# Will this change to a Trainium2 kernel pass its check?

The kernel runs 3 model parts in a row (falcon3, mt5d, qwen306) on the 8 cores of one Trainium2 chip. It is written with Tile and Bass and kept as a source tree under src/, which a build step joins into one file. The check builds it, runs it in the instruction-level simulator with the race detector on, and compares the outputs with a reference. The source before the change passes.

## The change

~~~diff
--- a/src/mt5d/cross.py
+++ b/src/mt5d/cross.py
@@ -13,7 +13,7 @@
     at, tokens = part(i)
     bank = k.bank[(0, 1, 2, 7)[i]][:, 0:24 * n * len(tiles)]
     x = p.x[:, at, tokens]
-    y0 = p.y0_all[:, core:core + n, :].rearrange("p r (i n) -> p i r n", i=6)[:, at]
+    y0 = p.h_all[:, core:core + n, :].rearrange("p r (i n) -> p i r n", i=6)[:, at]
     k.V.wait(full)
     x_in = k.V.up(k.dve.tensor_tensor(x.rearrange("p i (r n) -> p i r n", n=24), bank.rearrange("p (i r n) -> p i r n", r=n, n=24), y0, ALU.add))
     k.A.wait(x_in)
--- a/src/mt5d/ffn.py
+++ b/src/mt5d/ffn.py
@@ -1,8 +1,8 @@
 from src.common import norms
-from src.common.kernel import ACT, ALU
+from src.common.kernel import ACT, ALU, ds
 from src.common.tokens import pairs
-from src.mt5d import out
-from src.mt5d.config import DIM, HALVES
+from src.mt5d import out, qkv
+from src.mt5d.config import DIM, OWN
 def gain(k, n):
     return k.c.col("mt5d_g_m").unsqueeze(3).to_broadcast([128, 3, 2, n])
 def first(k, behind):
@@ -39,52 +39,43 @@
                              skip_group_check=True)
     k.V.wait(k.P.up(mm))
     return k.V.up(k.dve.scalar_tensor_tensor(p.next[:], p.l_x[:], c.core[:], o[:, 0:96].rearrange("p (i n) -> p i n", i=6), ALU.mult, ALU.add))
-def stream(k, banks, column, row):
-    p, c, sq = k.m, k.c, []
-    for u, bank in enumerate(banks):
-        b, at = k.bank[bank], slice(2 * u, 2 * u + 2)
-        k.V.wait(k.P.up(out.product(k, out.side_by_side(b, 192, 2 * u), p.wco, p.mix_all[1], (2 * u, 2 * u + 1), 0, 192)))
-        x_in = k.V.up(k.dve.tensor_tensor(p.x[:, at, :], b[:, 0:384].rearrange("p (i n) -> p i n", i=2), p.x[:, at, :], ALU.add))
-        k.A.wait(x_in)
-        for m in range(2):
-            h_in = k.act.activation(p.h[:, 2 * u + m, :], p.x[:, 2 * u + m, :], ACT.Copy, scale=c.col("mt5d_g_m")[:, u, m:m + 1])
-        p.h_in = k.A.up(h_in)
-        k.G.wait(x_in)
-        sq.append(k.G.up(k.pool.tensor_tensor(p.sq[:, at, :], p.x[:, at, :], p.x[:, at, :], ALU.mult)))
-    col, row = k.bank[column], k.bank[row]
-    k.P.wait(*sq)
-    for t, (lo, n) in enumerate(HALVES):
-        for j in range(6):
-            mm = k.pe.matmul(col[0:n, t:t + 1], p.sq[:, j, lo:lo + n], c.ones[:, 0:1], start=t == 0 and j == 0, stop=j == 5, skip_group_check=True)
-    full = k.P.up(mm)
-    r = [p.small[0:n, 17 + t:18 + t] for t, (_, n) in enumerate(HALVES)]
-    ready = [norms.power(k, r[t], col[0:n, t:t + 1], DIM, full)[1] for t, (_, n) in enumerate(HALVES)]
-    for t, (lo, n) in enumerate(HALVES):
-        k.V.wait(ready[t])
-        diag = k.V.up(k.dve.tensor_scalar(p.diag[0:n, t, 0:n], c.ident_f[0:n, 0:n], r[t], None, ALU.mult))
-    k.P.wait(diag)
-    for t, (lo, n) in enumerate(HALVES):
-        mm = k.pe.matmul(row[:, lo:lo + n], c.ones_f[0:n, :], p.diag[0:n, t, 0:n], start=True, stop=True, skip_group_check=True)
-    k.A.wait(k.P.up(mm))
-    p.r_in = k.A.up(k.act.copy(p.inv[:], row[:, 0:192]))
+def own_tokens(k):
+    p, at = k.m, ds(k.rank * OWN, OWN)
+    k.pool.tensor_copy(p.o_mix[:], p.mix_all[1][:, 0:6, at])
+    return k.G.up(k.pool.tensor_copy(p.o_x[:], p.x[:, :, at]))
+def own(k, banks, after):
+    p, c = k.m, k.c
+    a, col, row = (k.bank[i] for i in banks)
+    split = "p (r m) n -> p r m n"
+    k.P.wait(after)
+    k.V.wait(k.P.up(out.product(k, out.side_by_side(a, OWN), p.wco, p.o_mix, range(6), 0, OWN)), after)
+    x_in = k.V.up(k.dve.tensor_tensor(p.o_x[:], a[:, 0:144].rearrange("p (i n) -> p i n", i=6), p.o_x[:], ALU.add))
+    k.A.wait(x_in)
+    sq = k.A.up(k.act.activation(p.o_sq[:], p.o_x[:], ACT.Square))
+    k.V.wait(x_in)
+    k.V.up(k.dve.tensor_tensor(p.o_g[:].rearrange(split, m=2), p.o_x[:].rearrange(split, m=2), gain(k, OWN), ALU.mult))
+    k.P.wait(sq)
+    for i in range(6):
+        mm = k.pe.matmul(col[0:OWN, 0:1], p.o_sq[:, i, :], c.ones[:, 0:1], start=i == 0, stop=i == 5)
+    r = p.small[0:OWN, 16:17]
+    _, ready = norms.power(k, r, col[0:OWN, 0:1], DIM, k.P.up(mm))
+    k.V.wait(ready)
+    k.P.wait(k.V.up(k.dve.tensor_scalar(p.diag[:], c.ident_f[0:OWN, 0:OWN], r, None, ALU.mult)))
+    k.V.wait(k.P.up(k.pe.matmul(row[:, 0:OWN], c.ones_f[0:OWN, :], p.diag[:], start=True, stop=True)))
+    k.V.up(k.dve.tensor_tensor(p.o_h[:], p.o_g[:], row[:, 0:OWN].unsqueeze(1).to_broadcast([128, 6, OWN]), ALU.mult))
 def products(k, m):
-    p, b = k.m, k.bank[m]
-    k.P.wait(p.h_in)
+    p = k.m
     for i, w in enumerate((p.gate, p.up)):
-        for j in range(6):
-            mm = k.pe.matmul(b[:, 192 * i:192 * i + 192], w[:, j, 128 * m:128 * m + 128], p.h[:, j, :], start=i == 0 and j == 0, stop=j == 5,
-                             skip_group_check=True)
-    return k.P.up(mm)
+        full = qkv.product(k, w[:, :, 128 * m:128 * m + 128], k.bank[m], 192 * i)
+    return full
 def rest(k, full, banks):
     p, acts = k.m, []
-    wide = p.inv[:].unsqueeze(1).to_broadcast([128, 2, 192])
     for m in range(2):
-        k.V.wait(full[m], p.r_in)
-        k.A.wait(k.V.up(k.dve.tensor_tensor(p.g[m][:], k.bank[m][:, 0:384].rearrange("p (i n) -> p i n", i=2), wide, ALU.mult)))
-        acts.append(k.A.up(k.act.activation(p.act[m][:], p.g[m][:, 0, :], ACT.Gelu_apprx_tanh)))
+        k.A.wait(full[m])
+        acts.append(k.A.up(k.act.activation(p.act[m][:], k.bank[m][:, 0:192], ACT.Gelu_apprx_tanh)))
     for m in range(2):
         k.V.wait(acts[m])
-        hid = k.V.up(k.dve.tensor_tensor(p.hid[:, m, :], p.act[m][:], p.g[m][:, 1, :], ALU.mult))
+        hid = k.V.up(k.dve.tensor_tensor(p.hid[:, m, :], p.act[m][:], k.bank[m][:, 192:384], ALU.mult))
     k.P.wait(hid)
     for u, bank in enumerate(banks):
         b = k.bank[bank]
@@ -92,12 +83,12 @@
             for j in range(2):
                 mm = k.pe.matmul(b[:, 192 * (i % 2):192 * (i % 2) + 192], p.down[:, j, pairs(i)], p.hid[:, j, :],
                                  start=i % 2 == 0 and j == 0, stop=j == 1, skip_group_check=True)
-        k.V.wait(k.P.up(mm))
+        full = k.P.up(mm)
+        line, copy = (k.V, k.dve.tensor_copy) if u == 1 else (k.A, k.act.copy)
+        line.wait(full)
         for i in range(2):
-            x = p.x[:, 2 * u + i, :].rearrange("p (s n) -> p s n", s=8)
-            src = b[:, 192 * i:192 * i + 192].rearrange("p (s n) -> p s n", s=8)
-            part = k.dve.scalar_tensor_tensor(p.part[:, :, 2 * u + i, :], x, k.c.core[:], src, ALU.mult, ALU.add)
-        k.V.up(part)
+            part = copy(p.part[:, :, 2 * u + i, :], b[:, 192 * i:192 * i + 192].rearrange("p (s n) -> p s n", s=8))
+        line.up(part)
 def send_next(k):
     k.x.gather(k.m.next_in[:], k.m.next[:].rearrange("p i n -> p (i n)"), "R p f -> S p R f")
 def send(k):
--- a/src/mt5d/plan.py
+++ b/src/mt5d/plan.py
@@ -3,15 +3,15 @@
 class Plan:
     def __init__(self, a):
         self.w_in = {}
-        C = a.region("C", 16)
-        self.mem = C.take("m_mem", [128, 5, 768], BF16, (F_FRONT, F_WO2))
-        self.memT = C.take("m_memT", [128, 6, 640], BF16, (F_FRONT, F_WO2))
+        A = a.region("A", 24, 15)
+        self.mem = A.take("m_mem", [128, 5, 768], BF16, (F_FFN, M_QKV))
+        self.memT = A.take("m_memT", [128, 6, 640], BF16, (F_DOWN, M_QKV))
         A = a.region("A", 0, 24)
         self.wo = A.take("m_wo", [128, 6, 768], BF16, (F_FFN, M_CROSS))
         self.wco = A.take("m_wco", [128, 6, 768], BF16, (M_QKV, M_FFN))
-        self.x = A.take("m_x", [128, 6, 192], F32, (M_MID, Q_FFN))
+        self.x = A.take("m_x", [128, 6, 192], F32, (M_MID, M_FFN))
         self.sq = a.region("A", 45.75).take("m_sq", [128, 6, 192], BF16, (M_MID, M_FFN))
-        self.h = a.region("E", 8).take("m_h", [128, 6, 192], BF16, (M_MID, Q_FFN))
+        self.h = a.region("E", 8).take("m_h", [128, 6, 192], BF16, (M_MID, M_CROSS))
         D = a.region("D")
         for n in ("wck", "wcv", "wq", "wk", "wv", "wcq"):
             setattr(self, n, D.take("m_" + n, [128, 6, 128], BF16, (F_FRONT, M_CROSS)))
@@ -21,7 +21,7 @@
         self.gate = B.take("m_gate", [128, 6, 256], BF16, (F_FFN2, Q_FFN))
         self.up = B.take("m_up", [128, 6, 256], BF16, (F_FFN2, Q_FFN))
         self.down = B.take("m_down", [128, 2, 768], BF16, (F_FFN2, Q_FFN))
-        self.y0_all = B.take("m_y0_all", [128, 8, 144], BF16, (M_QKV, M_CROSS))
+        self.h_all = B.take("m_h_all", [128, 8, 144], BF16, (M_QKV, Q_FFN))
         self.r_all = B.take("m_r_all", [128, 8, 24], F32, (M_QKV, M_FFN))
         self.mix_all = [t.take(f"m_mix_all{i}", [128, 8, 192], BF16, (M_SELF, M_FFN)) for i, t in enumerate((B, D))]
         self.part_in = B.take("m_part_in", [128, 8, 144], BF16, (M_FFN, Q_OUT))
@@ -34,8 +34,11 @@
         self.l_r, self.l_g = (B.take("m_l_" + n, [128, w], F32, (M_FFN, M_FFN)) for n, w in (("r", 16), ("g", 64)))
         self.l_act = B.take("m_l_act", [128, 32], F32, (M_FFN, M_FFN))
         self.l_hid = B.take("m_l_hid", [128, 2, 16], BF16, (M_FFN, M_FFN))
-        self.g = [B.take(f"m_g{i}", [128, 2, 192], F32, (M_FFN, Q_FFN)) for i in range(2)]
         self.act = [B.take(f"m_act{i}", [128, 192], F32, (M_FFN, Q_FFN)) for i in range(2)]
+        self.o_mix = B.take("m_o_mix", [128, 6, 24], BF16, (M_FFN, M_FFN))
+        self.o_x, self.o_g = (B.take("m_o_" + n, [128, 6, 24], F32, (M_CROSS, Q_OUT)) for n in "xg")
+        self.o_sq, self.o_h = (B.take("m_o_" + n, [128, 6, 24], BF16, (M_FFN, Q_FFN)) for n in ("sq", "h"))
+        self.diag = B.take("m_diag", [24, 24], F32, (M_FFN, Q_FFN))
         S = a.region("S", 4, 4)
         live = (F_DOWN2, Q_FFN)
         self.y0 = S.take("m_y0", [128, 6, 24], BF16, live)
@@ -55,7 +58,6 @@
         self.cp = [S.take(f"m_cp{g}", [128, 640], BF16, (M_CROSS, M_CROSS)) for g in range(3)]
         self.cpT = [S.take(f"m_cpT{g}", [128, 5, 128], BF16, (M_CROSS, M_CROSS)) for g in range(3)]
         S = a.region("S", 16, 5)
-        self.diag = S.take("m_diag", [128, 2, 128], F32, (M_FFN, M_OUT))
         self.y1T = S.take("m_y1T", [128, 6, 24], BF16, (M_OUT, Q_OUT))
         self.y1r = S.take("m_y1r", [24, 768], BF16, (M_OUT, Q_OUT))
 
--- a/src/mt5d/qkv.py
+++ b/src/mt5d/qkv.py
@@ -7,14 +7,14 @@
         split = w[:].rearrange("p (r m) n -> p r m n", m=2)
         k.V.wait(*p.w_in[n])
         p.w_in[n] = [k.V.up(k.dve.tensor_tensor(split, split, k.c.col(gain).unsqueeze(3).to_broadcast([128, 3, 2, 128]), ALU.mult))]
-def send(k):
-    k.x.gather(k.m.y0_all[:], k.m.y0[:].rearrange("p i n -> p (i n)"), "R p f -> S p R f")
+def send(k, own):
+    k.x.gather(k.m.h_all[:], own[:].rearrange("p i n -> p (i n)"), "R p f -> S p R f")
 def send_factors(k):
     k.x.gather(k.m.r_all[:], k.m.r[:], "R p f -> S p R f")
 def product(k, w, b, at=0):
     p = k.m
     for j in range(6):
-        mm = k.pe.matmul(b[:, at:at + 192].rearrange("p (r n) -> p r n", r=8), w[:, j, :], p.y0_all[:, :, 24 * j:24 * j + 24],
+        mm = k.pe.matmul(b[:, at:at + 192].rearrange("p (r n) -> p r n", r=8), w[:, j, :], p.h_all[:, :, 24 * j:24 * j + 24],
                          start=at == 0 and j == 0, stop=j == 5, skip_group_check=True)
     return k.P.up(mm)
 def factored(k, out, b, n, full):
--- a/src/mt5d/reduce.py
+++ b/src/mt5d/reduce.py
@@ -1,10 +1,11 @@
 from src.common.arena import BF16
+from src.common.kernel import ALU
 from src.common.products import added
 def run(k, banks):
     p, c = k.m, k.c
     b = k.bank[banks[0]]
     k.V.wait(added(k, b[:, 0:144], lambda s: p.part_in[:, s, :]))
-    total = k.V.up(k.dve.tensor_copy(p.y1T[:], b[:, 0:144].rearrange("p (i n) -> p i n", i=6)))
+    total = k.V.up(k.dve.tensor_tensor(p.y1T[:], b[:, 0:144].rearrange("p (i n) -> p i n", i=6), p.o_x[:], ALU.add))
     b = k.bank[banks[1]].bitcast(BF16)
     k.P.wait(total)
     for i in range(6):
--- a/src/schedule.py
+++ b/src/schedule.py
@@ -27,7 +27,7 @@
         k.sp_rank = k.sp.partition_id()
         k.head = k.sp_rank % m_config.ACTIVE
         load.wo(k)
-        m_load.source(k)
+        load.gate_up(k, 0, "gate")
         k.c.make_rest(k)
         front.run(k)
     attention.send(k, 0)
@@ -37,21 +37,18 @@
     with Section(k):
         k.c.turn_cols(k, k.bank[6])
         front.own_x(k)
-        memory.turn(k, range(5), (0, 4, 7, 2, 5))
+        warm(k, 4, 11)
     for t in range(2):
         with Section(k):
             if t == 0:
                 k.w.hold_sent(p.mix[1])
-                load.gate_up(k, 0, "gate")
                 load.gate_up(k, 0, "up", 0, 1)
             wo.run(k, t)
         wo.send(k, t)
     with Section(k):
         wo.squares(k)
         wo.residual(k)
-        memory.keys(k, (4, 7))
-        memory.values(k, 3, 0, 4, k.A, k.act.copy)
-        memory.values(k, 6, 4, 5, k.V, k.dve.tensor_copy)
+        warm(k, 4, 14)
     wo.send_squares(k)
     wo.send_residual(k)
     with Section(k):
@@ -68,8 +65,8 @@
         down.first(k)
         down.product(k, (4, 5))
         m_load.heads(k)
+        m_load.source(k)
         load.down(k, 1, 4)
-        m_load.plain(k, "wo", "w_o")
     down.send(k)
 def mt5d(k):
     p = k.m
@@ -77,22 +74,25 @@
         qkv.gained(k, ("wq", "wk", "wv"), "mt5d_g_a")
         qkv.gained(k, ("wcq",), "mt5d_g_c")
         down.others(k, 6)
-        down.product(k, (6,))
+        memory.turn(k, (0, 1, 2), (4, 5, 7))
     with Section(k):
         tables(k, LN_EXP)
         p.norm.square(p.y0[:], reduce.add_up(k, 0, 4))
-        down.product(k, (8,), by_dve=True)
-    qkv.send(k)
+        memory.turn(k, (3, 4), (6, 7))
+    qkv.send(k, p.y0)
     with Section(k):
         k.w.hold(p.norm.factors(k.bank[5]))
-        q_load.keys(k, 0, 8)
-        down.product(k, (9,))
+        m_load.plain(k, "wo", "w_o")
+        q_load.keys(k, 0, 4)
+        memory.keys(k, (4, 0))
     qkv.send_factors(k)
     with Section(k):
-        down.product(k, (7, 10))
+        memory.values(k, 6, 0, 4, k.A, k.act.copy)
+        memory.values(k, 2, 4, 5, k.V, k.dve.tensor_copy)
     with Section(k):
         m_attention.run(k)
         k.w.hold(p.mix_in)
+        q_load.keys(k, 4, 8)
         m_load.plain(k, "wco", "w_co")
         m_load.paired(k, "gate", "w_gate")
         m_load.paired(k, "up", "w_up")
@@ -100,8 +100,8 @@
         load.down(k, 2, 4)
     m_attention.send(k, 0)
     with Section(k):
-        k.turner.run(k, 10, (0, 1, 2, 5))
-        down.product(k, (11,))
+        k.turner.run(k, 6, (0, 1, 2))
+        down.product(k, (7, 11), by_dve=True)
         reduce.copy(k)
         q_attention.zeros(k)
         q_qkv.gains(k)
@@ -112,27 +112,31 @@
         q_load.front(k, "kv")
         q_load.values(k, 0, 2)
     m_attention.send(k, 1)
-    down.send_rest(k, 0, 192)
     with Section(k):
-        k.turner.run(k, 6, (4, 5, 6))
-        down.product(k, (12, 13))
+        k.turner.run(k, 7, (4, 5, 6))
+        down.product(k, (6, 8))
     with Section(k):
         k.w.hold(m_ffn.first(k, lambda: tables(k, GELU)))
         q_load.values(k, 2, 8)
     m_ffn.send_next(k)
     with Section(k):
-        m_ffn.stream(k, (4, 5, 6), 0, 3)
+        m_ffn.own(k, (4, 5, 6), m_ffn.own_tokens(k))
         tables(k, LN_EXP)
+    qkv.send(k, p.o_h)
+    with Section(k):
+        down.product(k, (9, 10))
+        k.turner.run(k, 3, (4, 5, 6))
 def qwen306(k):
     p = k.q
     with Section(k):
         q_load.rest(k)
         q_qkv.take_x(k, 4)
+        tiles = [(14, down.fill(k, 14))]
+        q_qkv.run(k, 4, 5, 6, 7)
         units = [m_ffn.products(k, 0)]
-        q_qkv.run(k, 4, 5, 6, 7)
+        q_attention.scores(k, 4, 5, 6)
         units.append(m_ffn.products(k, 1))
-        q_attention.scores(k, 4, 5, 6)
-        tiles = [(i, down.fill(k, i)) for i in (14, 15)]
+        tiles.append((15, down.fill(k, 15)))
         q_attention.turned(k, 4, 5, 6)
         q_attention.mixed(k, 4)
         q_ffn.parts(k, p.wo, p.mix, 2, 7, p.part[0], p.mix_in, p.w_in["wo"])
@@ -144,9 +148,10 @@
         m_ffn.rest(k, units, (4, 5, 6))
         for i, full in tiles:
             down.move(k, i, k.bank[i % 4], full)
+        down.product(k, (12, 13))
         tables(k, LN_EXP)
     m_ffn.send(k)
-    down.send_rest(k, 192, 368)
+    down.send_rest(k, 0, 368)
     with Section(k):
         p.x_in = q_ffn.total(k, p.sum1, 5, p.x, p.x0)
         p.norm.begin(p.x[:], "qwen306_g_m", p.x_in, p.h)
@@ -180,7 +185,7 @@
     m.norm = Columns(k, m_config.TILES, m_config.OWN, m_config.DIM, m.ysq, m.r)
     q.norm = Columns(k, q_config.TILES, q_config.SEQ, q_config.DIM, q.sq, q.r)
     k.turner = cache.Turner(k)
-    into = (*f.mix_all, *f.x1_all, f.ssq_all, f.x1_own, *f.part_in, m.y0_all, m.r_all, *m.mix_all, m.part_in, m.next_in, q.sum1, q.sum2)
+    into = (*f.mix_all, *f.x1_all, f.ssq_all, f.x1_own, *f.part_in, m.h_all, m.r_all, *m.mix_all, m.part_in, m.next_in, q.sum1, q.sum2)
     k.x = Exchange(k, 21, [t[:] for t in into] + [t[:, :] for t in (k.y0_all, k.y1_all)])
     with tc.manual_schedule():
         falcon3(k)
~~~

## Review

The diff moves the mt5d FFN to a gathered h_all and reorders memory and down work. This look reads src/mt5d/plan.py: which regions, spans and lifetimes do the tiles have that the change moves?

~~~text
$ cat -n src/mt5d/plan.py | sed -n '1,70p'
1	from src.common.arena import BF16, F32
2	from src.common.stages import F_DOWN, F_DOWN2, F_FFN, F_FFN2, F_FRONT, F_WO2, M_CO, M_CROSS, M_FFN, M_MID, M_OUT, M_QKV, M_SELF, Q_ATT, Q_FFN, Q_OUT, Q_QKV
3	class Plan:
4	    def __init__(self, a):
5	        self.w_in = {}
6	        C = a.region("C", 16)
7	        self.mem = C.take("m_mem", [128, 5, 768], BF16, (F_FRONT, F_WO2))
8	        self.memT = C.take("m_memT", [128, 6, 640], BF16, (F_FRONT, F_WO2))
9	        A = a.region("A", 0, 24)
10	        self.wo = A.take("m_wo", [128, 6, 768], BF16, (F_FFN, M_CROSS))
11	        self.wco = A.take("m_wco", [128, 6, 768], BF16, (M_QKV, M_FFN))
12	        self.x = A.take("m_x", [128, 6, 192], F32, (M_MID, Q_FFN))
13	        self.sq = a.region("A", 45.75).take("m_sq", [128, 6, 192], BF16, (M_MID, M_FFN))
14	        self.h = a.region("E", 8).take("m_h", [128, 6, 192], BF16, (M_MID, Q_FFN))
15	        D = a.region("D")
16	        for n in ("wck", "wcv", "wq", "wk", "wv", "wcq"):
17	            setattr(self, n, D.take("m_" + n, [128, 6, 128], BF16, (F_FRONT, M_CROSS)))
18	        self.ck = D.take("m_ck", [128, 640], BF16, (F_FRONT, M_CROSS))
19	        self.cv = D.take("m_cv", [128, 5, 128], BF16, (F_FRONT, M_CROSS))
20	        B = a.region("B0")
21	        self.gate = B.take("m_gate", [128, 6, 256], BF16, (F_FFN2, Q_FFN))
22	        self.up = B.take("m_up", [128, 6, 256], BF16, (F_FFN2, Q_FFN))
23	        self.down = B.take("m_down", [128, 2, 768], BF16, (F_FFN2, Q_FFN))
24	        self.y0_all = B.take("m_y0_all", [128, 8, 144], BF16, (M_QKV, M_CROSS))
25	        self.r_all = B.take("m_r_all", [128, 8, 24], F32, (M_QKV, M_FFN))
26	        self.mix_all = [t.take(f"m_mix_all{i}", [128, 8, 192], BF16, (M_SELF, M_FFN)) for i, t in enumerate((B, D))]
27	        self.part_in = B.take("m_part_in", [128, 8, 144], BF16, (M_FFN, Q_OUT))
28	        self.next_in = B.take("m_next_in", [128, 8, 96], BF16, (M_FFN, Q_QKV))
29	        self.part = B.take("m_part", [128, 8, 6, 24], BF16, (M_SELF, Q_OUT))
30	        self.next = B.take("m_next", [128, 6, 16], BF16, (M_FFN, Q_ATT))
31	        self.hid = B.take("m_hid", [128, 2, 192], BF16, (M_FFN, Q_FFN))
32	        self.l_x = B.take("m_l_x", [128, 6, 16], F32, (M_FFN, M_FFN))
33	        self.l_sq, self.l_h = (B.take("m_l_" + n, [128, 6, 16], BF16, (M_FFN, M_FFN)) for n in ("sq", "h"))
34	        self.l_r, self.l_g = (B.take("m_l_" + n, [128, w], F32, (M_FFN, M_FFN)) for n, w in (("r", 16), ("g", 64)))
35	        self.l_act = B.take("m_l_act", [128, 32], F32, (M_FFN, M_FFN))
36	        self.l_hid = B.take("m_l_hid", [128, 2, 16], BF16, (M_FFN, M_FFN))
37	        self.g = [B.take(f"m_g{i}", [128, 2, 192], F32, (M_FFN, Q_FFN)) for i in range(2)]
38	        self.act = [B.take(f"m_act{i}", [128, 192], F32, (M_FFN, Q_FFN)) for i in range(2)]
39	        S = a.region("S", 4, 4)
40	        live = (F_DOWN2, Q_FFN)
41	        self.y0 = S.take("m_y0", [128, 6, 24], BF16, live)
42	        self.ysq = S.take("m_ysq", [128, 6, 24], BF16, live)
43	        self.r = S.take("m_r", [128, 24], F32, live)
44	        self.small = S.take("m_small", [128, 24], F32, live)
45	        self.qk = S.take("m_qk", [128, 2, 192], BF16, live)
46	        self.mix = S.take("m_mix", [128, 192], BF16, live)
47	        self.inv = S.take("m_inv", [128, 192], F32, live)
48	        self.memT_in, self.cv_in = [], []
49	        S = a.region("S", 13, 8)
50	        self.vT = S.take("m_vT", [128, 192], BF16, (M_QKV, M_SELF))
51	        self.v = S.take("m_v", [128, 2, 128], BF16, (M_QKV, M_SELF))
52	        self.p = [S.take(f"m_p{g}", [128, n], BF16, (M_SELF, M_SELF)) for g, n in enumerate((128, 128, 192))]
53	        self.pT = [S.take(f"m_pT{g}", [128, n, 128], BF16, (M_SELF, M_SELF)) for g, n in enumerate((1, 1, 2))]
54	        S = a.region("S", 13, 8)
55	        self.cp = [S.take(f"m_cp{g}", [128, 640], BF16, (M_CROSS, M_CROSS)) for g in range(3)]
56	        self.cpT = [S.take(f"m_cpT{g}", [128, 5, 128], BF16, (M_CROSS, M_CROSS)) for g in range(3)]
57	        S = a.region("S", 16, 5)
58	        self.diag = S.take("m_diag", [128, 2, 128], F32, (M_FFN, M_OUT))
59	        self.y1T = S.take("m_y1T", [128, 6, 24], BF16, (M_OUT, Q_OUT))
60	        self.y1r = S.take("m_y1r", [24, 768], BF16, (M_OUT, Q_OUT))
~~~

plan.py gave regions, offsets and lifetimes; the change puts m_mem and m_memT at region A offset 24 and lengthens or adds tiles in B0. Where does every other tile region lie, in A, B0, E and S, across src/?

~~~text
$ grep -rnE 'region\(|^F_|^M_|^Q_' src
src/qwen306/plan.py:6:        B = a.region("B1")
src/qwen306/plan.py:9:        self.kT = a.region("A", 24).take("q_kT", [128, 16, 512], BF16, (M_SELF, Q_ATT))
src/qwen306/plan.py:10:        C = a.region("C")
src/qwen306/plan.py:12:        self.sum1 = a.region("X").take("q_sum1", [128, 8, 128], BF16, (M_CO, Q_OUT))
src/qwen306/plan.py:13:        self.sum2 = a.region("B0", 29.5).take("q_sum2", [128, 8, 128], BF16, (M_CO, Q_OUT))
src/qwen306/plan.py:14:        A = a.region("A")
src/qwen306/plan.py:20:        E = a.region("E", 0, 8)
src/qwen306/plan.py:44:        S = a.region("S", 13, 5)
src/common/stages.py:1:F_FRONT, F_ATT, F_WO, F_WO2, F_FFN, F_FFN2, F_DOWN, F_DOWN2 = range(8)
src/common/stages.py:2:M_QKV, M_SELF, M_MID, M_CROSS, M_CO, M_FFN, M_OUT = range(8, 15)
src/common/stages.py:3:Q_QKV, Q_ATT, Q_WO, Q_FFN, Q_OUT = range(15, 20)
src/common/arena.py:29:    def region(self, name, at=0.0, size=None):
src/common/consts.py:16:        region = k.arena.region("K")
src/mt5d/plan.py:6:        C = a.region("C", 16)
src/mt5d/plan.py:9:        A = a.region("A", 0, 24)
src/mt5d/plan.py:13:        self.sq = a.region("A", 45.75).take("m_sq", [128, 6, 192], BF16, (M_MID, M_FFN))
src/mt5d/plan.py:14:        self.h = a.region("E", 8).take("m_h", [128, 6, 192], BF16, (M_MID, Q_FFN))
src/mt5d/plan.py:15:        D = a.region("D")
src/mt5d/plan.py:20:        B = a.region("B0")
src/mt5d/plan.py:39:        S = a.region("S", 4, 4)
src/mt5d/plan.py:49:        S = a.region("S", 13, 8)
src/mt5d/plan.py:54:        S = a.region("S", 13, 8)
src/mt5d/plan.py:57:        S = a.region("S", 16, 5)
src/falcon3/plan.py:8:        A = a.region("A")
src/falcon3/plan.py:13:        B = a.region("B0"), a.region("B1")
src/falcon3/plan.py:15:        C = a.region("C")
src/falcon3/plan.py:18:        self.x_gained = a.region("C").take("f_x_gained", [128, 2, 256], F32, (F_FRONT, F_WO2))
src/falcon3/plan.py:19:        E = a.region("E")
src/falcon3/plan.py:24:        self.part_in = [a.region(r, at).take(f"f_part_in{i}", [128, 8, n], BF16, live) for i, (r, at, n, live) in enumerate((
src/falcon3/plan.py:26:        self.part = [a.region("E", 8 + 2.25 * i).take(f"f_part{i}", [128, 8, n], BF16, (F_DOWN, last)) for i, (n, last) in enumerate((
src/falcon3/plan.py:28:        self.junk = a.region("E", 8).take("f_junk", [128, 2048], BF16, EARLY)
src/falcon3/plan.py:29:        S = a.region("S", 0, 8)
src/falcon3/plan.py:35:        F = a.region("S", 8, 9)
src/falcon3/plan.py:41:        W = a.region("S", 8, 8)
src/falcon3/plan.py:48:        T = a.region("S", 17, 4)
src/falcon3/plan.py:51:        self.plain = a.region("S", 20).take("f_plain", [128, 2, 256], BF16, EARLY)
src/falcon3/plan.py:52:        self.x_own = a.region("S", 19).take("f_x_own", [128, 2, 256], BF16, (F_FRONT, F_ATT))
src/falcon3/plan.py:53:        self.hid = a.region("S", 0).take("f_hid", [128, 8, 256], BF16, (F_FFN, M_CO))
src/falcon3/plan.py:54:        self.act = [a.region("S", 4 + 3 * t).take(f"f_act{t}", [128, 256], F32, (F_FFN, F_FFN2)) for t in range(2)]
src/falcon3/plan.py:55:        self.glu = [a.region("S", 16 + 2 * t).take(f"f_glu{t}", [128, 2, 256], F32, (F_FFN, F_FFN2)) for t in range(2)]
(41 lines in all)
~~~

The grep placed q_kT at A 24, q_sum2 at B0 29.5 and f_part0 at E 8. What does src/falcon3/plan.py place in A, B0, C, E and S, and until which stage?

~~~text
$ cat -n src/falcon3/plan.py | sed -n '1,58p'
1	from src.common.arena import BF16, F32
2	from src.falcon3.config import DOWN
3	from src.common.stages import F_ATT, F_DOWN, F_FFN, F_FFN2, F_FRONT, F_WO, F_WO2, M_CO, M_FFN, M_MID, M_OUT, M_QKV, M_SELF, Q_FFN, Q_OUT
4	EARLY = (F_FRONT, F_FRONT)
5	class Plan:
6	    def __init__(self, a):
7	        self.ffn_in = {}
8	        A = a.region("A")
9	        self.x_rows = A.take("f_x_rows", [128, 2, 2048], BF16, EARLY)
10	        self.xT = A.take("f_xT", [128, 16, 256], BF16, EARLY)
11	        self.wq, self.wk, self.wv = (A.take(f"f_w{n}", [128, 16, 256], BF16, EARLY) for n in "qkv")
12	        self.wo = A.take("f_wo", [128, 16, 256], BF16, (F_FRONT, F_WO2))
13	        B = a.region("B0"), a.region("B1")
14	        self.gate, self.up = ([r.take(f"f_{n}{g}", [128, 4, 1024], BF16, (F_FRONT, F_FFN)) for g in range(4)] for r, n in zip(B, ("gate", "up")))
15	        C = a.region("C")
16	        self.down_in = [[], [], []]
17	        self.down = [C.take(f"f_down{i}", [128, 8, 128 * (DOWN[i + 1] - DOWN[i])], BF16, (F_FFN, M_CO)) for i in range(3)]
18	        self.x_gained = a.region("C").take("f_x_gained", [128, 2, 256], F32, (F_FRONT, F_WO2))
19	        E = a.region("E")
20	        self.mix_all = [E.take(f"f_mix_all{t}", [128, 8, 256], BF16, (F_ATT, F_WO2)) for t in range(2)]
21	        self.x1_all = [E.take(f"f_x1_all{t}", [128, 8, 256], BF16, (F_WO, F_FFN2)) for t in range(2)]
22	        self.x1_own = E.take("f_x1_own", [128, 8, 64], BF16, (F_WO2, Q_FFN))
23	        self.ssq_all = E.take("f_ssq_all", [8, 256], F32, (F_WO, F_FFN))
24	        self.part_in = [a.region(r, at).take(f"f_part_in{i}", [128, 8, n], BF16, live) for i, (r, at, n, live) in enumerate((
25	            ("E", 0, 144, (F_DOWN, M_QKV)), ("A", 40, 368, (M_CO, Q_FFN))))]
26	        self.part = [a.region("E", 8 + 2.25 * i).take(f"f_part{i}", [128, 8, n], BF16, (F_DOWN, last)) for i, (n, last) in enumerate((
27	            (144, M_SELF), (368, Q_FFN)))]
28	        self.junk = a.region("E", 8).take("f_junk", [128, 2048], BF16, EARLY)
29	        S = a.region("S", 0, 8)
30	        self.q, self.k, self.v = (S.take(f"f_{n}", [128, 2, 256], BF16, (F_FRONT, F_ATT)) for n in "qkv")
31	        self.mix = [S.take(f"f_mix{t}", [128, 256], BF16, (F_ATT, F_WO2)) for t in range(2)]
32	        self.x_ownT = S.take("f_x_ownT", [128, 2, 256], BF16, (F_FRONT, F_WO2))
33	        self.rbc = S.take("f_rbc", [128, 256], F32, (F_FRONT, F_FFN2))
34	        self.small = S.take("f_small", [128, 16], F32, (F_FRONT, F_FFN))
35	        F = a.region("S", 8, 9)
36	        self.t1, self.t2 = (F.take(f"f_t{i}", [128, 2, 256], F32, EARLY) for i in (1, 2))
37	        self.tables = F.take("f_tables", [128, 2, 256], F32, EARLY)
38	        self.cos_rows, self.sin_rows = (F.take(f"f_{n}_rows", [128, 2, 128], BF16, EARLY) for n in ("cos", "sin"))
39	        self.diag = F.take("f_diag", [128, 2, 128], F32, EARLY)
40	        self.gain, self.gain_raw = F.take("f_gain", [128, 16], F32, EARLY), F.take("f_gain_raw", [128, 16], BF16, EARLY)
41	        W = a.region("S", 8, 8)
42	        self.x1f = [W.take(f"f_x1f{t}", [128, 2, 128], F32, (F_WO, F_FFN)) for t in range(2)]
43	        self.x1g = [W.take(f"f_x1g{t}", [128, 256], BF16, (F_WO, F_FFN)) for t in range(2)]
44	        self.sq = [W.take(f"f_sq{t}", [128, 256], BF16, (F_WO, F_WO2)) for t in range(2)]
45	        self.x1b = W.take("f_x1b", [128, 8, 64], BF16, (F_WO, F_FFN))
46	        self.ssq = W.take("f_ssq", [1, 256], F32, (F_WO, F_FFN))
47	        self.diag2 = W.take("f_diag2", [128, 2, 128], F32, (F_WO, F_FFN))
48	        T = a.region("S", 17, 4)
49	        self.p = [T.take(f"f_p{t}", [128, 256], BF16, (F_ATT, F_ATT)) for t in range(2)]
50	        self.pT = [T.take(f"f_pT{t}", [128, 2, 128], BF16, (F_ATT, F_ATT)) for t in range(2)]
51	        self.plain = a.region("S", 20).take("f_plain", [128, 2, 256], BF16, EARLY)
52	        self.x_own = a.region("S", 19).take("f_x_own", [128, 2, 256], BF16, (F_FRONT, F_ATT))
53	        self.hid = a.region("S", 0).take("f_hid", [128, 8, 256], BF16, (F_FFN, M_CO))
54	        self.act = [a.region("S", 4 + 3 * t).take(f"f_act{t}", [128, 256], F32, (F_FFN, F_FFN2)) for t in range(2)]
55	        self.glu = [a.region("S", 16 + 2 * t).take(f"f_glu{t}", [128, 2, 256], F32, (F_FFN, F_FFN2)) for t in range(2)]
56	        Y = a.region("S", 8, 5)
57	        self.y0T = Y.take("f_y0T", [128, 16, 32], BF16, (F_DOWN, Q_OUT))
58	        self.y0r = Y.take("f_y0r", [32, 2048], BF16, (M_OUT, Q_OUT))
~~~

How does src/common/arena.py give an offset to a tile and does it check lifetimes for overlaps?

~~~text
$ cat -n src/common/arena.py | sed -n '1,42p'
1	from concourse import mybir
2	KIB = 1024
3	REGIONS = {"K": 7, "A": 48, "B0": 32, "B1": 32, "C": 32, "D": 15, "E": 18, "S": 21, "X": 2.5}
4	F32, BF16 = mybir.dt.float32, mybir.dt.bfloat16
5	SIZE = {F32: 4, BF16: 2}
6	def row_bytes(shape, dtype):
7	    size = SIZE[dtype]
8	    for n in shape[1:]:
9	        size *= n
10	    return size
11	class Arena:
12	    def __init__(self, nc):
13	        self.nc, self.total = nc, int(sum(REGIONS.values()) * KIB)
14	        self.base = -(-nc._sbuf_addr_for_side(None) // 32) * 32
15	        self.slab = nc.alloc_sbuf_tensor("slab", [128, self.total], mybir.dt.uint8)
16	        self.taken, self.constants = [], set()
17	        self.bank = [nc.alloc_psum_tensor(f"bank{i}", [128, 512], F32) for i in range(8)]
18	        self.tensors = {b.name: b for b in self.bank}
19	    def place(self, name, shape, dtype, at, live):
20	        end = at + row_bytes(shape, dtype)
21	        assert at % 32 == 0 and end <= self.total, (name, at, end)
22	        for other, lo, hi, span in self.taken:
23	            apart = at >= hi or end <= lo or live[0] > span[1] or span[0] > live[1]
24	            assert apart, f"{name} {at}..{end} {live} meets {other} {lo}..{hi} {span}"
25	        self.taken.append((name, at, end, live))
26	        t = self.nc.alloc_sbuf_tensor_at(name, list(shape), dtype, offset=self.base + at)
27	        self.tensors[t.name] = t
28	        return t
29	    def region(self, name, at=0.0, size=None):
30	        names = list(REGIONS)
31	        start = int(sum(REGIONS[n] for n in names[:names.index(name)]) * KIB)
32	        end = start + int(REGIONS[name] * KIB)
33	        at = start + int(at * KIB)
34	        return Region(self, at, end if size is None else at + int(size * KIB))
35	class Region:
36	    def __init__(self, arena, at, end):
37	        self.arena, self.at, self.end = arena, at, end
38	    def take(self, name, shape, dtype, live):
39	        t = self.arena.place(name, shape, dtype, self.at, live)
40	        self.at += -(-row_bytes(shape, dtype) // 32) * 32
41	        assert self.at <= self.end, f"{name}: region over by {self.at - self.end}"
42	        return t
~~~

In what order does src/schedule.py run the sections before the change, from line 1 to line 75?

~~~text
$ cat -n src/schedule.py | sed -n '1,75p'
1	from src.common.consts import Consts
2	from src.common.exchange import Exchange
3	from src.common.kernel import Kernel
4	from src.common.lines import Section
5	from src.common.norms import Columns
6	from src.common.warm import warm
7	from src.falcon3 import attention, down, ffn, front, load, plan, reduce, wo
8	from src.mt5d import attention as m_attention, config as m_config, cross, ffn as m_ffn, load as m_load, memory, plan as m_plan, qkv, reduce as m_reduce
9	from src.qwen306 import attention as q_attention, cache, config as q_config, ffn as q_ffn, load as q_load, plan as q_plan, qkv as q_qkv
10	LN_EXP, SILU, GELU = "natural_log_exp_and_others", "silu_and_others", "gelu_apprx_tanh_and_others"
11	def tables(k, name):
12	    k.act.preload_act_table_set(name)
13	def falcon3(k):
14	    p = k.f
15	    with Section(k):
16	        tables(k, LN_EXP)
17	        k.w.depth = 6
18	        load.x(k)
19	        k.c.make(k)
20	        load.gain(k)
21	        load.turn_rows(k)
22	        k.c.load(k)
23	        k.rank = k.pool.partition_id()
24	        load.own_x(k)
25	        k.c.load_core(k)
26	        load.qkv(k)
27	        k.sp_rank = k.sp.partition_id()
28	        k.head = k.sp_rank % m_config.ACTIVE
29	        load.wo(k)
30	        m_load.source(k)
31	        k.c.make_rest(k)
32	        front.run(k)
33	    attention.send(k, 0)
34	    with Section(k):
35	        attention.second(k)
36	    attention.send(k, 1)
37	    with Section(k):
38	        k.c.turn_cols(k, k.bank[6])
39	        front.own_x(k)
40	        memory.turn(k, range(5), (0, 4, 7, 2, 5))
41	    for t in range(2):
42	        with Section(k):
43	            if t == 0:
44	                k.w.hold_sent(p.mix[1])
45	                load.gate_up(k, 0, "gate")
46	                load.gate_up(k, 0, "up", 0, 1)
47	            wo.run(k, t)
48	        wo.send(k, t)
49	    with Section(k):
50	        wo.squares(k)
51	        wo.residual(k)
52	        memory.keys(k, (4, 7))
53	        memory.values(k, 3, 0, 4, k.A, k.act.copy)
54	        memory.values(k, 6, 4, 5, k.V, k.dve.tensor_copy)
55	    wo.send_squares(k)
56	    wo.send_residual(k)
57	    with Section(k):
58	        k.w.hold_sent(p.x1g[1])
59	        k.w.depth = 4
60	        load.gate_up(k, 0, "up", 1, 2)
61	        load.gate_up(k, 1)
62	        ffn.start(k)
63	        for group in (2, 3):
64	            load.gate_up(k, group)
65	        load.down(k, 0, 4)
66	        k.w.depth = 6
67	        ffn.finish(k, lambda: tables(k, SILU))
68	        down.first(k)
69	        down.product(k, (4, 5))
70	        m_load.heads(k)
71	        load.down(k, 1, 4)
72	        m_load.plain(k, "wo", "w_o")
73	    down.send(k)
74	def mt5d(k):
75	    p = k.m
~~~

In what order do the mt5d and qwen306 sections run, from line 74 on?

~~~text
$ cat -n src/schedule.py | sed -n '74,150p'
74	def mt5d(k):
75	    p = k.m
76	    with Section(k):
77	        qkv.gained(k, ("wq", "wk", "wv"), "mt5d_g_a")
78	        qkv.gained(k, ("wcq",), "mt5d_g_c")
79	        down.others(k, 6)
80	        down.product(k, (6,))
81	    with Section(k):
82	        tables(k, LN_EXP)
83	        p.norm.square(p.y0[:], reduce.add_up(k, 0, 4))
84	        down.product(k, (8,), by_dve=True)
85	    qkv.send(k)
86	    with Section(k):
87	        k.w.hold(p.norm.factors(k.bank[5]))
88	        q_load.keys(k, 0, 8)
89	        down.product(k, (9,))
90	    qkv.send_factors(k)
91	    with Section(k):
92	        down.product(k, (7, 10))
93	    with Section(k):
94	        m_attention.run(k)
95	        k.w.hold(p.mix_in)
96	        m_load.plain(k, "wco", "w_co")
97	        m_load.paired(k, "gate", "w_gate")
98	        m_load.paired(k, "up", "w_up")
99	        m_load.plain(k, "down", "w_down")
100	        load.down(k, 2, 4)
101	    m_attention.send(k, 0)
102	    with Section(k):
103	        k.turner.run(k, 10, (0, 1, 2, 5))
104	        down.product(k, (11,))
105	        reduce.copy(k)
106	        q_attention.zeros(k)
107	        q_qkv.gains(k)
108	    with Section(k):
109	        cross.run(k)
110	        k.w.hold(p.mix_in)
111	        q_load.front(k, "q")
112	        q_load.front(k, "kv")
113	        q_load.values(k, 0, 2)
114	    m_attention.send(k, 1)
115	    down.send_rest(k, 0, 192)
116	    with Section(k):
117	        k.turner.run(k, 6, (4, 5, 6))
118	        down.product(k, (12, 13))
119	    with Section(k):
120	        k.w.hold(m_ffn.first(k, lambda: tables(k, GELU)))
121	        q_load.values(k, 2, 8)
122	    m_ffn.send_next(k)
123	    with Section(k):
124	        m_ffn.stream(k, (4, 5, 6), 0, 3)
125	        tables(k, LN_EXP)
126	def qwen306(k):
127	    p = k.q
128	    with Section(k):
129	        q_load.rest(k)
130	        q_qkv.take_x(k, 4)
131	        units = [m_ffn.products(k, 0)]
132	        q_qkv.run(k, 4, 5, 6, 7)
133	        units.append(m_ffn.products(k, 1))
134	        q_attention.scores(k, 4, 5, 6)
135	        tiles = [(i, down.fill(k, i)) for i in (14, 15)]
136	        q_attention.turned(k, 4, 5, 6)
137	        q_attention.mixed(k, 4)
138	        q_ffn.parts(k, p.wo, p.mix, 2, 7, p.part[0], p.mix_in, p.w_in["wo"])
139	    q_ffn.send(k, p.sum1, p.part[0])
140	    with Section(k):
141	        k.w.hold_sent(p.part[0])
142	        q_load.plain(k, "down", "w_down")
143	        tables(k, GELU)
144	        m_ffn.rest(k, units, (4, 5, 6))
145	        for i, full in tiles:
146	            down.move(k, i, k.bank[i % 4], full)
147	        tables(k, LN_EXP)
148	    m_ffn.send(k)
149	    down.send_rest(k, 192, 368)
150	    with Section(k):
~~~

Plans and arena show placement checked by assertion; mt5d's tiles from the start of B0 end below q_sum2, by sizes printed. Hazards: reuse of h_all by a second gather; A 24 against early tiles and kT; PSUM banks. How does exchange.py order gathers?

~~~text
$ cat -n src/common/exchange.py | sed -n '1,42p'
1	from concourse import mybir
2	from concourse.libnrt import ArmIdentity, get_dma_mask_from_physical
3	ARMS = 128
4	def core_of(arm, rank):
5	    first = int(arm) - int(arm) % 8
6	    chip = [ArmIdentity(first + q, n=ARMS) for q in range(8)]
7	    return next(a.pa for a in chip if a.logical % 8 == rank)
8	def route(arm, source, target):
9	    return get_dma_mask_from_physical(core_of(arm, source).phys, core_of(arm, target).phys)
10	class Exchange:
11	    def __init__(self, k, sems, shared):
12	        self.tc = k.tc
13	        self.block = k.tc.collective(replica_groups=[list(range(8))], sems=sems, shared_outs=shared)
14	        self.cc = self.block.__enter__()
15	        self.free = list(self.cc.sems)
16	    def send(self, dst, src, late, **pattern):
17	        sem = self.free.pop(0)
18	        arrival = sem, self.cc.remote_dma_broadcast_einops(dst, src, remote_sem=sem, **pattern), dst
19	        if late:
20	            return arrival
21	        self.arrive(arrival)
22	    def arrive(self, arrival, block=False):
23	        sem, inc, dst = arrival
24	        self.cc.wait_inc(sem, inc, acquire=[dst], block_collective=block)
25	    def gather(self, dst, src, pattern, late=False):
26	        return self.send(dst, src, late, repeat=pattern)
27	    def scatter(self, dst, src, pattern):
28	        self.send(dst, src, False, rearrange=pattern)
29	    def to_first(self, dst, slot, src):
30	        sem = self.free.pop(0)
31	        for arm in self.tc.SwitchCoreId([mybir.EngineType.Pool], n=ARMS):
32	            rank, target = arm.logical % 8, core_of(arm, 0)
33	            self.cc.remote_dma(slot(rank), src, remote_sem=sem, pid=target.pnc, routing_id=target.rid,
34	                               dma_engine_mask=route(arm, rank, 0))
35	        return sem, dst
36	    def first_has(self, *arrivals):
37	        for arm in self.tc.SwitchCoreId([mybir.EngineType.Pool], n=ARMS):
38	            if arm.logical % 8 == 0:
39	                for sem, dst in arrivals:
40	                    self.cc.wait_inc(sem, sum(route(arm, r, 0).bit_count() for r in range(8)), acquire=[dst])
41	    def close(self):
42	        self.block.__exit__(None, None, None)
~~~

Which banks and waits do fill, move, product, others and send_rest in src/falcon3/down.py use?

~~~text
$ cat -n src/falcon3/down.py | sed -n '1,44p'
1	from src.common.tokens import pairs
2	from src.falcon3.config import DOWN, MT5
3	def move(k, i, b, full, by_dve=False):
4	    p = k.f
5	    line, copy = (k.V, k.dve.tensor_copy) if i % 2 or by_dve else (k.A, k.act.copy)
6	    line.wait(full)
7	    for at, n in ((0, 24), (24, 8)) if i >= MT5 else ((0, 24),):
8	        src = b[:, 8 * at:8 * at + 8 * n].rearrange("p (s n) -> p s n", s=8)
9	        last = copy(p.part[1][:, :, 32 * (i - MT5) + at:32 * (i - MT5) + at + n] if i >= MT5 else p.part[0][:, :, 24 * i:24 * i + 24], src)
10	    p.bank_free[i % 4] = line.up(last)
11	def matmul(k, i, j):
12	    p, n = k.f, 256 if i >= MT5 else 192
13	    part = next(g for g in range(3) if i < DOWN[g + 1])
14	    k.P.wait(p.hid_in[j], p.down_in[part][j])
15	    return k.pe.matmul(k.bank[i % 4][:, 0:n], p.down[part][:, j, pairs(i - DOWN[part])], p.hid[:, j, 0:n], start=j == 0, stop=j == 7)
16	def others(k, bank):
17	    p, b = k.f, k.bank[bank]
18	    for i in range(MT5):
19	        for j in range(8):
20	            mm = k.pe.matmul(b[:, 64 * i:64 * i + 64], p.down[0][:, j, pairs(i)], p.hid[:, j, 192:256], start=i == 0 and j == 0, stop=j == 7,
21	                             skip_group_check=True)
22	    k.A.wait(k.P.up(mm))
23	    out = p.part[1][:, :, 320:368].rearrange("p s (i n) -> p s i n", i=MT5)
24	    k.A.up(k.act.copy(out, b[:, 0:384].rearrange("p (i s n) -> p s i n", i=MT5, s=8)))
25	def first(k):
26	    p = k.f
27	    k.P.wait(*(p.bank_free[i] for i in range(4)))
28	    for j in range(8):
29	        for i in range(4):
30	            mm = matmul(k, i, j)
31	            if j == 7:
32	                move(k, i, k.bank[i], k.P.up(mm))
33	def fill(k, i):
34	    k.P.wait(k.f.bank_free[i % 4])
35	    for j in range(8):
36	        mm = matmul(k, i, j)
37	    return k.P.up(mm)
38	def product(k, tiles, by_dve=False):
39	    for i in tiles:
40	        move(k, i, k.bank[i % 4], fill(k, i), by_dve)
41	def send(k):
42	    k.x.scatter(k.f.part_in[0][:], k.f.part[0][:], "R p S f -> S p R f")
43	def send_rest(k, lo, hi):
44	    k.x.scatter(k.f.part_in[1][:, :, lo:hi], k.f.part[1][:, :, lo:hi], "R p S f -> S p R f")
~~~

Those lines show that fill waits bank_free. Open: cross-core reuse of h_all, key halves. In src/mt5d/cross.py, who reads y0_all and which marks lead from that read to the mix that is sent?

~~~text
$ cat -n src/mt5d/cross.py | sed -n '1,80p'
1	from src.common import norms, softmax
2	from src.common.kernel import ACT, ALU, X
3	from src.mt5d import attention, out
4	from src.mt5d.config import DIM, GROUPS, HALVES, SCALE
5	PARTS = (((0, 1), 0, 6), ((2, 3), 0, 6), ((4, 5), 0, 6), (tuple(range(6)), 6, 2))
6	R, MINUS = 12, 14
7	def part(i):
8	    tiles, core, n = PARTS[i]
9	    return slice(tiles[0], tiles[-1] + 1), slice(24 * core, 24 * core + 24 * n)
10	def stream(k, i, full):
11	    p = k.m
12	    tiles, core, n = PARTS[i]
13	    at, tokens = part(i)
14	    bank = k.bank[(0, 1, 2, 7)[i]][:, 0:24 * n * len(tiles)]
15	    x = p.x[:, at, tokens]
16	    y0 = p.y0_all[:, core:core + n, :].rearrange("p r (i n) -> p i r n", i=6)[:, at]
17	    k.V.wait(full)
18	    x_in = k.V.up(k.dve.tensor_tensor(x.rearrange("p i (r n) -> p i r n", n=24), bank.rearrange("p (i r n) -> p i r n", r=n, n=24), y0, ALU.add))
19	    k.A.wait(x_in)
20	    return x_in, k.A.up(k.act.copy(p.h[:, at, tokens], x))
21	def squares(k, i, x_in):
22	    p, at = k.m, (slice(None), *part(i))
23	    k.A.wait(x_in)
24	    return k.A.up(k.act.activation(p.sq[at], p.x[at], ACT.Square))
25	def q(k, t, bank, tiles):
26	    p = k.m
27	    lo, n = HALVES[t]
28	    for j in tiles:
29	        mm = k.pe.matmul(bank[:, 0:n], p.wcq[:, j, :], p.h[:, j, lo:lo + n], start=j == 0, stop=j == 5)
30	    return mm
31	def sums(k, t, bank, after):
32	    p = k.m
33	    lo, n = HALVES[t]
34	    k.P.wait(*after)
35	    for row in range(0, 128, n):
36	        for j in range(6):
37	            mm = k.pe.matmul(bank[row:row + n, 0:1], p.sq[:, j, lo:lo + n], k.c.ones[:, 0:1], start=j == 0, stop=j == 5)
38	    return k.P.up(mm)
39	def scores(k, g):
40	    p = k.m
41	    for head, token, n, row in GROUPS[g]:
42	        half = slice(64 * head, 64 * head + 64)
43	        for bank, lo, hi in ((g, 0, 512), (3 + g, 512, 640)):
44	            mm = k.pe.matmul(k.bank[bank][row:row + n, 0:hi - lo], p.qk[half, 0, token:token + n], p.ck[half, lo:hi], start=True, stop=True)
45	    return k.P.up(mm)
46	def maxima(k, g, full, factor):
47	    p = k.m
48	    m, m2, r, minus = (p.small[:, i:i + 1] for i in (g, 3 + g, R + g // 2, MINUS + g // 2))
49	    k.V.wait(full)
50	    k.dve.reduce_max(m, k.bank[g][:], X)
51	    last = k.V.up(k.dve.reduce_max(m2, k.bank[3 + g][:, 0:128], X))
52	    if g != 1:
53	        k.V.wait(factor)
54	        last = k.V.up(k.dve.tensor_scalar(minus, r, -1.0, None, ALU.mult))
55	    k.V.wait(last)
56	    return k.V.up(k.dve.scalar_tensor_tensor(m, m, m2, minus, ALU.max, ALU.mult))
57	def exps(k, g, ready):
58	    p = k.m
59	    m, scale = (p.small[:, i:i + 1] for i in (g, R + g // 2))
60	    softmax.exps(k, p.cp[g][:, 0:512], k.bank[g][:], m, scale, ready)
61	    return softmax.exps(k, p.cp[g][:, 512:640], k.bank[3 + g][:, 0:128], m, scale, ready)
62	def run(k):
63	    p = k.m
64	    mix, w = p.mix_all[0], p.wo
65	    k.P.wait(*p.w_in["wo"], *p.w_in["wcq"])
66	    full = [k.P.up(out.product(k, out.side_by_side(k.bank[u], 144, 2 * u), w, mix, (2 * u, 2 * u + 1), 0, 144)) for u in range(3)]
67	    side, marks, sq = out.side_by_side(k.bank[7], 48), [], []
68	    for u in range(3):
69	        marks.append(stream(k, u, full[u]))
70	        if u < 2:
71	            sq.append(squares(k, u, marks[u][0]))
72	    k.P.wait(marks[1][1])
73	    q(k, 0, k.bank[6], range(4))
74	    out.product(k, side, w, mix, (0, 1, 2), 144, 48)
75	    k.P.wait(marks[2][1])
76	    q_in = k.P.up(q(k, 0, k.bank[6], (4, 5)))
77	    full = k.P.up(out.product(k, side, w, mix, (3, 4, 5), 144, 48, first=False))
78	    sq.append(squares(k, 2, marks[2][0]))
79	    k.A.wait(q_in)
80	    q_in = k.A.up(k.act.activation(p.qk[:, 0, 0:128], k.bank[6][:, 0:128], ACT.Copy, scale=SCALE))
~~~

In src/qwen306/cache.py, which key rows does each turned tile need, and how are banks cycled?

~~~text
$ cat -n src/qwen306/cache.py | sed -n '1,17p'
1	from src.common.arena import BF16
2	class Turner:
3	    def __init__(self, k):
4	        self.next = 0
5	    def run(self, k, count, banks):
6	        p, free = k.q, {}
7	        for i in range(count):
8	            b, bank = self.next, banks[i % len(banks)]
9	            self.next += 1
10	            ps = k.bank[bank].bitcast(BF16)
11	            k.P.wait(free.get(bank), p.w_in["k_rows"][b // 2])
12	            for t in range(4):
13	                full = k.pe.transpose(ps[:, 128 * t:128 * t + 128], p.k_rows[:, b, t, :], k.c.ident[:])
14	            line, copy = (k.A, k.act.copy) if b % 5 in (1, 3) else (k.V, k.dve.tensor_copy)
15	            line.wait(k.P.up(full))
16	            free[bank] = line.up(copy(p.kT[:, b, :], ps[:, 0:512]))
17	        return list(free.values())
~~~

In src/qwen306/load.py, what does keys(lo, hi) load?

~~~text
$ cat -n src/qwen306/load.py | sed -n '1,24p'
1	def paired(k, name, source):
2	    dst = getattr(k.q, name)
3	    src = k.ins["qwen306_" + source].rearrange("(c p m) n -> p c (m n)", p=128, m=2)
4	    k.q.w_in[name] = [k.w.load(dst, dst[:].rearrange("p (c m) n -> p c (m n)", m=2), src)]
5	def plain(k, name, source):
6	    dst = getattr(k.q, name)
7	    k.q.w_in[name] = [k.w.load(dst, dst[:], k.ins["qwen306_" + source].rearrange("(k p) n -> p k n", p=128))]
8	def past(k, name, source, lo, hi):
9	    dst = getattr(k.q, name)
10	    src = k.ins[source].rearrange("b o (p t) d -> p (b o) (t d)", p=128)
11	    for h in range(lo, hi):
12	        mark = k.w.load(dst, dst[:, 2 * h:2 * h + 2].rearrange("p b t d -> p b (t d)"), src[:, 2 * h:2 * h + 2, :])
13	        k.q.w_in.setdefault(name, []).append(mark)
14	def keys(k, lo, hi):
15	    past(k, "k_rows", "qwen306_k_past", lo, hi)
16	def front(k, names):
17	    for n in names:
18	        paired(k, "w" + n, "w_" + n)
19	def values(k, lo, hi):
20	    past(k, "v_past", "qwen306_v_past", lo, hi)
21	def rest(k):
22	    plain(k, "wo", "w_o")
23	    paired(k, "gate", "w_gate")
24	    paired(k, "up", "w_up")
~~~

The lines up to 80 follow the reads of y0_all only part of the way to the sent mix. In src/mt5d/cross.py lines 81 to 104, which marks end the section and does mix_in follow the fourth part?

~~~text
$ cat -n src/mt5d/cross.py | sed -n '81,104p'
81	    factor = norms.rsqrt(k, p.small[:, R:R + 1], k.bank[5][:, 0:1], DIM, sums(k, 0, k.bank[5], sq))
82	    x_in, h_in = stream(k, 3, full)
83	    late = squares(k, 3, x_in)
84	    k.P.wait(q_in)
85	    ready = [maxima(k, 0, scores(k, 0), factor)]
86	    second = scores(k, 1)
87	    k.P.wait(h_in)
88	    q_in = k.P.up(q(k, 1, k.bank[7], range(6)))
89	    k.V.wait(q_in)
90	    q_in = k.V.up(k.dve.tensor_scalar(p.qk[:, 0, 128:192], k.bank[7][:, 0:64], SCALE, None, ALU.mult))
91	    ready.append(maxima(k, 1, second, factor))
92	    read, factor = norms.power(k, p.small[:, R + 1:R + 2], k.bank[5][:, 0:1], DIM, sums(k, 1, k.bank[5], [late, factor]))
93	    k.P.wait(q_in, read)
94	    ready.append(maxima(k, 2, scores(k, 2), factor))
95	    done = [exps(k, g, ready[g]) for g in range(3)]
96	    turn = lambda g: attention.turned(k, p.cp[g], p.cpT[g], [(g, 0, k.V, k.dve.tensor_copy)] + [(3 + g, 2, k.A, k.act.copy)] * (g == 2), done[g])
97	    weigh = lambda g: attention.weighed(k, g, p.cv, p.cpT[g], 640, turns[g])
98	    turns = [turn(0), turn(1)]
99	    k.P.wait(*p.cv_in)
100	    marks = [weigh(0)]
101	    turns.append(turn(2))
102	    marks += [weigh(1), weigh(2)]
103	    for t in range(2):
104	        attention.divided(k, t, *marks[t + 1])
~~~

cross.py lines 82 to 104 show the fourth part feeding q for tokens 128 to 191 before the scores of group 2. Does the changed kernel pass?

## Verdict

1. The change reuses h_all for a second gather, normalizes own tokens before sending, moves m_mem and m_memT to A 24, and reorders loads, turns and down tiles.
2. Placement: m_mem and m_memT take 7.5 KiB each, A 24 to 39, until M_QKV; q_kT starts at M_SELF and f_wk, f_wv are EARLY. Arena.place asserts overlaps.
3. h_all: own needs mix_all[1] from cores 0 to 5. Each core sends that after cross.run, whose reads of h_all at line 16 lead through x_in, h and q to the scores (lines 66 to 94). That likely orders the remote overwrite; the marks in attention.divided were not read.
4. Banks: down.product((12, 13)) refills banks 0 and 1. rest reads them before hid, and the PE waits for hid, so the refill is ordered.
5. Keys: the first turner run needs k_rows loads 0 to 2 of the four issued early; later runs follow loads 3 to 7 (cache.py line 11).
6. Exchange: one send_rest goes, one qkv.send comes, so the count of semaphores holds.
7. Values: o_x replaces x times core in the sum, and the factor moves before the products.
8. Open: the runtime slice on Pool, bank 4 of warm against own_x, and Square under the Gelu table. The slice weighs most; it likely lowers.

Forecast: passes.

## The check

~~~text
tile_stack_falcon3_mt5d_qwen306.py: 41 modules, 1855 lines
Relative error of output 0 in the simulator: 4.505e-03
Relative error of output 1 in the simulator: 7.323e-03
Relative error of output 2 in the simulator: 7.299e-03
1 passed
~~~

## What the pass rests on

The check passed with relative errors of at most 7.323e-03. Those lines did not show which wait carries the pass. In src/mt5d/ffn.py, Pool writes o_mix in own_tokens and PE reads it in own, in one section. Is the PE wait on the Pool mark what keeps this read right?

In src/mt5d/ffn.py, own_tokens copies this core's 24 token columns of mix_all[1] into o_mix on Pool, and own has the PE multiply wco by o_mix. Both stand in one Section, where the marks of the kernel order the engines. The line k.P.wait(after) makes PE wait for the Pool mark behind both copies. Without it, the first matmuls of own can read o_mix before Pool has written it; the copies likely take longer than PE leaves.

~~~diff
--- a/src/mt5d/ffn.py
+++ b/src/mt5d/ffn.py
@@ -47,7 +47,6 @@
     p, c = k.m, k.c
     a, col, row = (k.bank[i] for i in banks)
     split = "p (r m) n -> p r m n"
-    k.P.wait(after)
     k.V.wait(k.P.up(out.product(k, out.side_by_side(a, OWN), p.wco, p.o_mix, range(6), 0, OWN)), after)
     x_in = k.V.up(k.dve.tensor_tensor(p.o_x[:], a[:, 0:144].rearrange("p (i n) -> p i n", i=6), p.o_x[:], ALU.add))
     k.A.wait(x_in)
~~~

The build succeeds. In the simulator the PE matmul of own reads o_mix before or while Pool writes it, so the check fails, likely as an uninitialized or conflicting read of m_o_mix, otherwise as RaceCondition.

~~~text
tile_stack_falcon3_mt5d_qwen306.py: 41 modules, 1854 lines
E   concourse.bass_interp.WorkerFailure: Worker process crashed during simulation: 2 (exit code 1), 3 (exit code 1), 4 (exit code 1), 5 (exit code 1), 6 (exit code 1), 7 (exit code 1), 8 (exit code 1)
E   Worker 2 raised RuntimeError: Attempt to read data for sbuf tensor timed_kernel/m_o_mix_211 (id: 124) accessed memory that's potentially conflicting with
E     - timed_kernel/f_gate3_117 (debug: Some(OpDebugInfo(OpDebugInfoData { op_name: None, tensorizer_id: None, filename: Some("tile_stack_falcon3_mt5d_qwen306.py"), lineno: Some(29), bass_funcname: Some("common_arena__Arena.place"), kernel_name: Some("test_tile_stack_falcon3_mt5d_qwen306:timed_kernel"), 
E    [len(self.mem_ids) = 193]
E   caused by RuntimeError: in instruction I-2581: OpDebugInfo(OpDebugInfoData { op_name: None, tensorizer_id: None, filename: Some("tile_stack_falcon3_mt5d_qwen306.py"), lineno: Some(88), bass_funcname: Some("common_lines__Engine.__getattr__.<locals>.call"), kernel_name: Some("test_tile_stack_falcon3_mt5d_qwen306:timed_kernel"), 
E   (The other workers' errors are in this exception's `raised`, and on stderr.)
1 failed
~~~

## Why

In src/mt5d/ffn.py, own_tokens copies 24 token columns of mix_all[1] into m_o_mix on Pool, and own has PE multiply wco by m_o_mix in the same Section. The line k.P.wait(after) makes PE wait for the Pool mark behind the copies, and the changed kernel passed with it. With that line alone removed, the run failed: worker 2's read of m_o_mix met memory potentially conflicting with f_gate3, an earlier tensor of region B0. The runs do not isolate the second gather into h_all, the refill of banks 0 and 1, or the move of m_mem and m_memT. In these runs, PE's read of a tile written by Pool in the same Section held with a PE wait on Pool's mark, as for m_sq in stream before the change, and failed where own lost that wait.

Read before the verdict: src/mt5d/plan.py:1-70, src/falcon3/plan.py:1-58, src/common/arena.py:1-42, src/schedule.py:1-75, src/schedule.py:74-150, src/common/exchange.py:1-42, src/falcon3/down.py:1-44, src/mt5d/cross.py:1-80, src/qwen306/cache.py:1-17, src/qwen306/load.py:1-24, src/mt5d/cross.py:81-104.
